# Will this change to a Trainium2 kernel pass its check?

The kernel runs 3 model parts in a row (whispd, granmoe, helium) on the 8 cores of one Trainium2 chip. It is written with Tile and Bass and kept as a source tree under src/, which a build step joins into one file. The check builds it, runs it in the instruction-level simulator with the race detector on, and compares the outputs with a reference. The source before the change passes.

## The change

~~~diff
--- a/src/granmoe/loads.py
+++ b/src/granmoe/loads.py
@@ -19,5 +19,6 @@
         rows, step = k.ins["granmoe_w_down"][e].rearrange("(p c) n -> p c n", c=4), 1 if (e, "wd") in TRICKLE else 4
         for c in range(0, 4, step):
             out.append(Load(f"wd{e}.{c}", getattr(k.t, f"wd{e}")[:, c : c + step, :], rows[:, c : c + step, :], (), step == 1))
-    return out
+    early = next(i for i, load in enumerate(out) if load.name.startswith("wg2"))
+    return out[:early], out[early:]
 
--- a/src/helium/attend.py
+++ b/src/helium/attend.py
@@ -8,24 +8,24 @@
 from src.helium.qkv import sparse
 def scores(k):
     t = k.t
-    wait(k, k.pe, ("hel.dve", 4), ("hel.act", 5))
+    wait(k, k.pe, ("hel.dve", 5), ("hel.act", 5))
     out = k.ps[2][0:PAIRS, 0:KEYS]
     chain(k.pe, out, [(t.q_sparse[:, PAIRS * b : PAIRS * b + PAIRS], t.keys_t[:, b, 0:KEYS]) for b in range(B)], opens=True).then_inc(k.sem("hel.pe"), 1)
 def soft(k):
     t, d, out = k.t, k.sem("hel.dve"), k.ps[2][0:PAIRS, 0:KEYS]
     wait(k, k.dve, ("hel.pe", 7))
     softmax.negated_max(k.dve, t.hel_max[:], out).then_inc(d, 1)
-    wait(k, k.act, ("hel.dve", 5))
+    wait(k, k.act, ("hel.dve", 6))
     k.act.activation(out=t.weights[:], in_=out, func=FN.Exp, bias=t.hel_max[:, 0:1], accum_out=t.hel_sum[:]).then_inc(k.sem("hel.act"), 1)
     wait(k, k.dve, ("hel.act", 6))
     k.dve.reciprocal(out=t.hel_sum[:], in_=t.hel_sum[:]).then_inc(d, 1)
-    k.dve.wait_ge(d, 6)
+    k.dve.wait_ge(d, 7)
     k.dve.tensor_scalar(out=t.shares[:], in0=t.weights[:], scalar1=t.hel_sum[:, 0:1], scalar2=None, op0=MUL).then_inc(d, 1)
-    k.dve.wait_ge(d, 7)
+    k.dve.wait_ge(d, 8)
     k.dve.tensor_scalar(out=t.newest[:], in0=t.batch[:], scalar1=t.weights[:, E : E + 1], scalar2=t.hel_sum[:, 0:1], op0=MUL, op1=MUL).then_inc(d, 1)
 def turned(k):
     t = k.t
-    wait(k, k.pe, ("hel.dve", 8), ("hel.act", 3))
+    wait(k, k.pe, ("hel.dve", 9), ("hel.act", 3))
     turn(k.pe, [(k.pb[3][:, 0:PAIRS], t.shares[:, 0:E]), (k.pb[3][0:B, PAIRS : 2 * PAIRS], t.newest[:])], t.ident).then_inc(k.sem("hel.pe"), 1)
     wait(k, k.dve, ("hel.pe", 8))
     k.dve.tensor_copy(out=sparse(t.p_sparse), in_=k.pb[3][:, 0:PAIRS].rearrange("s (g b) -> s b g", g=2)[:, 0:B, :]).then_inc(k.sem("hel.dve"), 1)
@@ -33,17 +33,17 @@
 def mix(k, index):
     t = k.t
     need(k, k.pe, index, "v_cache")
-    wait(k, k.pe, ("hel.dve", 10))
+    wait(k, k.pe, ("hel.dve", 11))
     out = k.ps[4][0:PAIRS, 0:E]
     pairs = [(t.p_sparse[:, PAIRS * b : PAIRS * b + PAIRS], t.v_cache[:, b, :]) for b in range(B)]
     chain(k.pe, out, pairs + [(t.newest_t[:], t.qkv[:, 3 * E : 4 * E])], opens=True).then_inc(k.sem("hel.pe"), 1)
     wait(k, k.dve, ("hel.pe", 9))
     for g in range(2):
         k.dve.tensor_copy(out=t.mix_h[:, E * g : E * g + E], in_=out[32 * g : 32 * g + B, :]).then_inc(k.sem("hel.dve"), 1)
-    wait(k, k.pe, ("hel.dve", 12))
+    wait(k, k.pe, ("hel.dve", 13))
     turn(k.pe, [(k.pb[5][0:16, B * j : B * j + B], t.mix_h[:, j:256:16]) for j in range(16)], t.ident).then_inc(k.sem("hel.pe"), 1)
     wait(k, k.dve, ("hel.pe", 10))
     k.dve.tensor_copy(out=t.mix_ht[:], in_=k.pb[5][0:16, 0 : 16 * B]).then_inc(k.sem("hel.dve"), 1)
-    wait(k, k.pool, ("hel.dve", 13))
+    wait(k, k.pool, ("hel.dve", 14))
     exchange.gather(k, "mix_h", t.mix_hall[:].rearrange("p j b -> p (j b)"), t.mix_ht[:], "R e c -> S (R e) c")
 
--- a/src/helium/cache.py
+++ b/src/helium/cache.py
@@ -26,7 +26,7 @@
         dve.scalar_tensor_tensor(out=t.turn_all[:, out], in0=t.ident[:, src], scalar=t.turn_by[:, 2:3], in1=t.turned_cos[:, out], op0=MUL, op1=ADD).then_inc(d, 1)
 def keys(k, n, index):
     t, bank = k.t, k.pb[5 + n]
-    need(k, k.pe, index, "k_cache")
+    need(k, k.pe, index, f"k_cache.{n}")
     turn(k.pe, [(bank[:, E * i : E * i + E], t.k_cache[:, GROUP * n + i, :]) for i in range(GROUP)], t.ident).then_inc(k.sem("cache.turned"), 1)
     engine = k.act if n == 1 else k.dve
     wait(k, engine, ("cache.turned", n + 1), ("mlp.down", 2))
--- a/src/helium/fold.py
+++ /dev/null
@@ -1,18 +0,0 @@
-from src.common.kinds import ADD, FN, MUL
-from src.common.order import wait
-from src.common.stream import need
-from src.helium.config import CHUNKS
-def chunk(k, c, index):
-    t = k.t
-    if c == 0:
-        for h in (0, 1):
-            for n in ("q", "k", "v"):
-                for engine in (k.act, k.dve):
-                    need(k, engine, index, f"w{n}_h.{h}")
-        wait(k, k.act, ("rot.dve", 1))
-    wait(k, k.act, ("fold.dve", max(c - 1, 0)))
-    second = t.second[:, c % 2, :]
-    k.act.activation(out=second, in_=t.wqkv[:, CHUNKS + c, :], func=FN.Copy, scale=t.hel_gain[:, CHUNKS + c : CHUNKS + c + 1]).then_inc(k.sem("fold.act"), 1)
-    wait(k, k.dve, ("fold.act", c + 1), ("rot.dve", 1))
-    k.dve.scalar_tensor_tensor(out=t.wqkv[:, c, :], in0=t.wqkv[:, c, :], scalar=t.hel_gain[:, c : c + 1], in1=second, op0=MUL, op1=ADD).then_inc(k.sem("fold.dve"), 1)
-
--- a/src/helium/loads.py
+++ b/src/helium/loads.py
@@ -1,5 +1,6 @@
 from src.common.stream import Load
-READ = (("moe.turned", 2),)
+READ_OUT = (("heads.pe", 2), ("cq.pe", 1))
+READ_OUT2 = (("heads2.pe", 2),)
 def vectors(k):
     t = k.t
     rows = [(t.hel_gain_in[:].rearrange("p (h c) -> p h c", h=2), k.ins["helium_g_a"].rearrange("(h p c) -> p h c", h=2, c=8))]
@@ -7,17 +8,16 @@
         src = k.ins["helium_" + name].rearrange("o i -> i o")
         rows += [(out[odd:128:2, :], src) for odd in (0, 1)]
     return rows
+def cached_keys(k):
+    src = k.ins["helium_k_past"].rearrange("b o s e -> s (b o) e")
+    return [Load(f"k_cache.{n}", k.t.k_cache[:, 8 * n : 8 * n + 8, :], src[:, 8 * n : 8 * n + 8, :], READ_OUT + READ_OUT2, True) for n in range(3)]
 def weights(k):
-    t = k.t
-    wqkv = t.wqkv[:].rearrange("p (h c) n -> p h c n", h=2)
-    proj = lambda name: k.ins["helium_w_" + name].rearrange("(h p c) n -> p h c n", h=2, c=8)
-    cache = lambda name: k.ins[f"helium_{name}_past"].rearrange("b o s e -> s (b o) e")
-    out = []
-    for name, lo, hi in (("q", 0, 256), ("k", 256, 384), ("v", 384, 512)):
-        for h in range(2):
-            out.append(Load(f"w{name}_h.{h}", wqkv[:, h, :, lo:hi], proj(name)[:, h], READ))
-    out.append(Load("k_cache", t.k_cache[:], cache("k"), READ))
-    out.append(Load("v_cache", t.v_cache[:], cache("v"), READ))
-    out.append(Load("woh", t.woh[:], k.ins["helium_w_o"].rearrange("(p j) n -> p j n", j=16), READ))
+    t, out = k.t, []
+    for name in ("q", "k", "v"):
+        src = k.ins["helium_w_" + name].rearrange("(h p c) n -> p h c n", h=2, c=8)
+        dst = getattr(t, f"w{name}_h")[:].rearrange("p (h c) n -> p h c n", h=2)
+        out.append(Load(f"w{name}_h", dst, src, READ_OUT))
+    out.append(Load("v_cache", t.v_cache[:], k.ins["helium_v_past"].rearrange("b o s e -> s (b o) e"), READ_OUT2))
+    out.append(Load("woh", t.woh[:], k.ins["helium_w_o"].rearrange("(p j) n -> p j n", j=16), READ_OUT))
     return out
 
--- a/src/helium/output.py
+++ b/src/helium/output.py
@@ -6,7 +6,7 @@
 from src.helium.config import B
 def residual(k):
     t = k.t
-    wait(k, k.pe, ("hel.dve", 4))
+    wait(k, k.pe, ("hel.dve", 5))
     chain(k.pe, k.ps[6][0:B, 0:256], [(t.ident[0:B, 0:B], t.x2[:, ds(k.at.pe_column, 256)])], opens=True)
 def emit(k, index):
     t = k.t
@@ -15,6 +15,6 @@
     chain(k.pe, k.ps[6][0:B, 0:256], [(t.mix_hall[:, j, :], t.woh[:, j, :]) for j in range(16)]).then_inc(k.sem("hel.pe"), 1)
     wait(k, k.dve, ("hel.pe", 11))
     k.dve.tensor_copy(out=t.y_own[:], in_=k.ps[6][0:B, 0:256]).then_inc(k.sem("hel.dve"), 1)
-    wait(k, k.pool, ("hel.dve", 14))
+    wait(k, k.pool, ("hel.dve", 15))
     exchange.to_root(k, "y2", lambda rank: (t.y2[:, rank, :], t.y_own[:]))
 
--- a/src/helium/plan.py
+++ b/src/helium/plan.py
@@ -3,7 +3,9 @@
 from src.granmoe import plan as before
 from src.whispd import plan as whispd
 STREAM, _ = lay("stream", 0, [
-    ("wqkv", [128, 16, 512], BF16),
+    ("wq_h", [128, 16, 256], BF16),
+    ("wk_h", [128, 16, 128], BF16),
+    ("wv_h", [128, 16, 128], BF16),
     ("woh", [128, 16, 256], BF16),
     ("k_cache", [128, 24, 128], BF16),
     ("v_cache", [128, 24, 128], BF16),
@@ -28,7 +30,7 @@
     ("turn_all", [128, 128], BF16),
 ])
 LOW, LOW_END = lay("state", before.LOW_END, [
-    ("h_h", [128, 8, 24], BF16),
+    ("h_h", [128, 16, 24], BF16),
     ("squares", [128, 192], BF16),
     ("hel_rstd", [24, 1], F32),
     ("qkv", [24, 512], BF16),
@@ -40,7 +42,6 @@
     ("newest", [64, 24], BF16),
     ("newest_t", [24, 64], BF16),
 ])
-FAR, _ = lay("state", whispd.STATE_END, [("second", [128, 2, 512], BF16)])
 assert LOW_END <= whispd.AT["keys_c"]
-PLACES = STREAM + CONSTS + LOW + FAR
+PLACES = STREAM + CONSTS + LOW
 
--- a/src/helium/qkv.py
+++ b/src/helium/qkv.py
@@ -1,14 +1,19 @@
 from src.common.kinds import FN, MUL
 from src.common.matmul import chain
 from src.common.order import wait
+from src.common.stream import need
 from src.common.transpose import turn
 from src.helium import tokens
 from src.helium.config import B, CHUNKS, E, SCALE, STEP
-def project(k):
+def project(k, index):
     t, pe = k.t, k.pe
-    wait(k, pe, ("hel.dve", 1), ("fold.dve", CHUNKS))
-    for c in range(CHUNKS):
-        last = pe.matmul(k.ps[4][0:B, :], lhsT=t.h_h[:, c, :], rhs=t.wqkv[:, c, :], start=c == 0, stop=c == CHUNKS - 1, skip_group_check=True)
+    parts = ((t.wq_h, 0, 256), (t.wk_h, 256, 384), (t.wv_h, 384, 512))
+    for s in range(2 * CHUNKS):
+        wait(k, pe, ("hel.dve", s // CHUNKS + 1))
+        for n, (w, lo, hi) in enumerate(parts):
+            if s == 0:
+                need(k, pe, index, ("wq_h", "wk_h", "wv_h")[n])
+            last = pe.matmul(k.ps[4][0:B, lo:hi], lhsT=t.h_h[:, s, :], rhs=w[:, s, :], start=s == 0 and n == 0, stop=s == 2 * CHUNKS - 1, skip_group_check=True)
     last.then_inc(k.sem("hel.pe"), 1)
     tokens.factor(k)
     wait(k, k.dve, ("hel.pe", 2), ("hel.act", 3))
@@ -17,11 +22,11 @@
     return tensor[:].rearrange("p (b x) -> p b x", x=STEP)[:, :, 0:33:32]
 def rotate(k):
     t, pe = k.t, k.pe
-    wait(k, pe, ("hel.dve", 2), ("cache.copied_dve", 2), ("cache.copied", 1))
+    wait(k, pe, ("hel.dve", 3), ("cache.copied_dve", 2), ("cache.copied", 1))
     turn(pe, [(k.pb[5][:, B * i : B * i + B], t.qkv[:, E * i : E * i + E]) for i in range(3)], t.ident).then_inc(k.sem("hel.pe"), 1)
     wait(k, k.dve, ("hel.pe", 4))
     k.dve.tensor_copy(out=t.qk_t[:], in_=k.pb[5][:, 0 : 3 * B]).then_inc(k.sem("hel.dve"), 1)
-    wait(k, pe, ("hel.dve", 3), ("rot.dve", 8))
+    wait(k, pe, ("hel.dve", 4), ("rot.dve", 8))
     chain(pe, k.ps[6][:, 0:B], [(t.turn_all[:], t.qk_t[:, 0:B])], opens=True).then_inc(k.sem("hel.pe"), 1)
     chain(pe, k.ps[7][:, 0 : 2 * B], [(t.turn_all[:], t.qk_t[:, B : 3 * B])], opens=True).then_inc(k.sem("hel.pe"), 1)
     wait(k, k.dve, ("hel.pe", 5), ("cache.zero", 2))
--- a/src/helium/tokens.py
+++ b/src/helium/tokens.py
@@ -1,5 +1,5 @@
 from src.common import exchange
-from src.common.kinds import FN
+from src.common.kinds import FN, MUL
 from src.common.matmul import chain
 from src.common.order import wait
 from src.common.transpose import turn
@@ -9,8 +9,13 @@
     exchange.landed(k, k.pe, "x2")
     turn(k.pe, [(k.pb[2][:, B * c : B * c + B], t.x2[:, c:1024:CHUNKS]) for c in range(CHUNKS)], t.ident).then_inc(k.sem("hel.pe"), 1)
     wait(k, k.dve, ("hel.pe", 1))
-    k.dve.tensor_copy(out=t.h_h[:], in_=k.pb[2][:, 0 : CHUNKS * B].rearrange("p (c b) -> p c b", c=CHUNKS)).then_inc(k.sem("hel.dve"), 1)
-    wait(k, k.act, ("hel.dve", 1))
+    x = k.pb[2][:, 0 : CHUNKS * B].rearrange("p (c b) -> p c b", c=CHUNKS)
+    wait(k, k.dve, ("rot.dve", 1))
+    for h in range(2):
+        some = slice(CHUNKS * h, CHUNKS * h + CHUNKS)
+        gain = t.hel_gain[:, some].rearrange("p (c o) -> p c o", o=1).broadcast_to([128, CHUNKS, B])
+        k.dve.tensor_tensor(out=t.h_h[:, some, :], in0=x, in1=gain, op=MUL).then_inc(k.sem("hel.dve"), 1)
+    wait(k, k.act, ("hel.dve", 2))
     k.act.activation(out=t.squares[:], in_=k.pb[2][:, 0 : CHUNKS * B], func=FN.Square).then_inc(k.sem("hel.act"), 1)
 def factor(k):
     t = k.t
--- a/src/schedule.py
+++ b/src/schedule.py
@@ -3,13 +3,14 @@
 from src.granmoe import combine, experts
 from src.granmoe import loads as granmoe_loads
 from src.granmoe import tokens as granmoe_tokens
-from src.helium import attend, cache, fold, output
+from src.helium import attend, cache, output
 from src.helium import loads as helium_loads
 from src.helium import qkv as helium_qkv
 from src.helium import tokens as helium_tokens
 from src.whispd import biases, cross_attn, cross_kv, cross_q, handover, loads, mlp, norms, out_proj, qkv, self_attn
 def emit(k):
-    every = loads.weights(k) + granmoe_loads.weights(k) + helium_loads.weights(k)
+    early, late = granmoe_loads.weights(k)
+    every = loads.weights(k) + early + helium_loads.cached_keys(k) + late + helium_loads.weights(k)
     index = {load.name: i for i, load in enumerate(every)}
     enter(k, every)
     whispd(k, index)
@@ -88,7 +89,9 @@
     cache.rotation(k)
     cache.zeros(k)
     exchange.blank_elsewhere(k, k.t.y0_rest, k.t.y1, k.t.y2)
-    warm.spin(k, 60, bank=4)
+    for n in range(3):
+        cache.keys(k, n, index)
+    warm.spin(k, 16, bank=4)
     granmoe_tokens.turned(k)
     granmoe_tokens.factor(k)
     tables.silu(k)
@@ -97,19 +100,13 @@
     combine.part(k)
 def helium(k, index):
     tables.logs(k)
-    warm.spin(k, 20, bank=3)
+    warm.spin(k, 36, bank=3)
     combine.scatter_helium(k)
-    for n in range(3):
-        cache.keys(k, n, index)
-    for c in range(4):
-        fold.chunk(k, c, index)
     combine.gather_helium(k)
-    for c in range(4, 8):
-        fold.chunk(k, c, index)
-    warm.spin(k, 20, bank=4)
+    warm.spin(k, 36, bank=4)
     helium_tokens.emit(k)
     combine.scattered(k)
-    helium_qkv.project(k)
+    helium_qkv.project(k, index)
     helium_qkv.rotate(k)
     attend.scores(k)
     attend.soft(k)
--- a/src/whispd/loads.py
+++ b/src/whispd/loads.py
@@ -21,7 +21,7 @@
     w, src, n = getattr(k.t, dst), k.ins["whispd_" + name].rearrange("(p c) n -> p c n", c=6), 6 // pieces
     return [Load(f"{dst}.{i}", w[:, n * i : n * i + n, :], src[:, n * i : n * i + n, :], after if i == 0 else (), trickle) for i in range(pieces)]
 def weights(k):
-    mem = k.ins["whispd_mem"].rearrange("(i p) d -> p i d", p=128)
+    mem = k.ins["whispd_mem"].rearrange("(p i) d -> p i d", p=128)
     down = k.ins["whispd_w_down"].rearrange("(m p) n -> p m n", p=128)
     mem = [Load(f"mem.{a}", k.t.mem[:, a:b, :], mem[:, a:b, :]) for a, b in ((0, 1), (1, 3), (3, 6))]
     heads = (("heads", 32), ("heads.left", 32))
~~~

## Review

Nothing has been read yet beyond the change itself, which moves the Helium weights, key cache and gain folding, and takes Load and need from src/common/stream.py. This look asks how the loads are queued, what the after tuple of a Load makes the queue wait for, and what need waits for.

~~~text
$ cat -n src/common/stream.py | sed -n '1,20p'
1	RING, TRICKLE = 8, 3
2	class Load:
3	    def __init__(self, name, dst, src, after=(), trickle=False):
4	        self.name, self.dst, self.src, self.after, self.trickle = name, dst, src, after, trickle
5	def slot(k, i):
6	    return k.sem(f"stream.{i % RING}")
7	def complete(k, engine, i):
8	    engine.wait_ge(slot(k, i), 16 * (i // RING + 1))
9	def issue(k, loads):
10	    for i, load in enumerate(loads):
11	        for name, count in load.after:
12	            k.sp.wait_ge(k.sem(name), count)
13	        ahead = i - (TRICKLE if load.trickle else RING)
14	        if ahead >= 0:
15	            complete(k, k.sp, ahead)
16	        if load.trickle and i >= RING:
17	            complete(k, k.sp, i - RING)
18	        k.sp.dma_start(out=load.dst, in_=load.src).then_inc(slot(k, i), 16)
19	def need(k, engine, index, name):
20	    complete(k, engine, index[name])
~~~

In the stream, a load waits its after tuple, then load i-3 if trickle, and load i-8. This look asks what src/schedule.py orders in rows 80 to 131, around the moved cache.keys.

~~~text
$ cat -n src/schedule.py | sed -n '80,131p'
80	    tables.gelu(k)
81	    mlp.up(k, index)
82	    mlp.quarter(k)
83	    tables.logs(k)
84	    mlp.down(k, index)
85	    handover.emit(k)
86	def granmoe(k, index):
87	    granmoe_tokens.gain(k)
88	    cache.rotation(k)
89	    cache.zeros(k)
90	    exchange.blank_elsewhere(k, k.t.y0_rest, k.t.y1, k.t.y2)
91	    warm.spin(k, 60, bank=4)
92	    granmoe_tokens.turned(k)
93	    granmoe_tokens.factor(k)
94	    tables.silu(k)
95	    granmoe_tokens.eighth(k)
96	    experts.emit(k, index)
97	    combine.part(k)
98	def helium(k, index):
99	    tables.logs(k)
100	    warm.spin(k, 20, bank=3)
101	    combine.scatter_helium(k)
102	    for n in range(3):
103	        cache.keys(k, n, index)
104	    for c in range(4):
105	        fold.chunk(k, c, index)
106	    combine.gather_helium(k)
107	    for c in range(4, 8):
108	        fold.chunk(k, c, index)
109	    warm.spin(k, 20, bank=4)
110	    helium_tokens.emit(k)
111	    combine.scattered(k)
112	    helium_qkv.project(k)
113	    helium_qkv.rotate(k)
114	    attend.scores(k)
115	    attend.soft(k)
116	    combine.output(k)
117	    warm.spin(k, 16, bank=4)
118	    attend.turned(k)
119	    attend.mix(k, index)
120	    output.residual(k)
121	    warm.spin(k, 30, bank=7)
122	    output.emit(k, index)
123	def settle(k):
124	    exchange.landed(k, k.pool, "meet")
125	    sent = {"meet": 16, "heads": 32, "kv.in0": 16, "kv.in1": 16, "heads2": 32, "slices": 32, "x2_in": 16, "x2": 16, "y1_in": 16, "mix_h": 16, "y1": 8}
126	    exchange.left(k, k.pool, *sent.items())
127	    exchange.left_by_some(k, "y0", 64, handover.READERS)
128	    exchange.left_by_some(k, "y0_rest", 8, handover.OTHERS)
129	    exchange.at_root(k, ("y0_rest", 24), ("y1", 64))
130	    exchange.left(k, k.pool, ("y2", 8))
131	    exchange.at_root(k, ("y2", 64))
~~~

Order of rows 80 to 131 of the schedule is known; memory placement is not. This look asks which tensors src/whispd/plan.py places, and at what offsets, in the stream area that the new Helium weights now occupy earlier.

~~~text
$ cat -n src/whispd/plan.py | sed -n '1,62p'
1	from src.common import plan as shared
2	from src.common.arena import lay
3	from src.common.kinds import BF16, F32
4	STREAM, _ = lay("stream", 0, [
5	    ("wq", [128, 6, 192], BF16),
6	    ("wk", [128, 6, 192], BF16),
7	    ("wv", [128, 6, 192], BF16),
8	    ("mem", [128, 6, 768], BF16),
9	    ("wck", [128, 6, 192], BF16),
10	    ("wcv", [128, 6, 192], BF16),
11	    ("wo", [128, 6, 768], BF16),
12	    ("wcq", [128, 6, 192], BF16),
13	    ("wco", [128, 6, 768], BF16),
14	    ("wup", [128, 6, 768], BF16),
15	    ("wdown", [128, 6, 768], BF16),
16	])
17	CONSTS, CONSTS_END = lay("consts", shared.END, [
18	    ("rows", [1, 4224], BF16),
19	    ("gains_in", [128, 36], BF16),
20	    ("gains", [128, 36], F32),
21	    ("k_bias", [128, 2, 3], F32),
22	    ("v_bias", [128, 2, 192], BF16),
23	])
24	STATE, STATE_END = lay("state", 0, [
25	    ("x", [96, 2, 768], BF16),
26	    ("xn", [96, 2, 768], BF16),
27	    ("h_t", [128, 6, 192], BF16),
28	    ("ln_stats", [96, 2, 2, 6], F32),
29	    ("ln_mean", [96, 2, 2], F32),
30	    ("ln_rstd", [96, 2], F32),
31	    ("ln_shift", [96, 1], F32),
32	    ("neg", [96, 3], BF16),
33	    ("neg9", [96, 9], F32),
34	    ("inverse", [96, 3], F32),
35	    ("queries", [65, 3, 96], BF16),
36	    ("keys", [65, 3, 192], BF16),
37	    ("values", [96, 2, 3, 65], BF16),
38	    ("probs", [96, 2, 288], BF16),
39	    ("mixed", [96, 192], BF16),
40	    ("mix_t", [32, 576], BF16),
41	    ("mix_all", [128, 6, 96], BF16),
42	    ("queries_c", [65, 3, 96], BF16),
43	    ("keys_c", [65, 12, 3, 128], BF16),
44	    ("values_c", [128, 12, 3, 65], BF16),
45	    ("mem_t", [128, 2, 6, 128], BF16),
46	    ("mix_t2", [32, 576], BF16),
47	    ("mix_all2", [128, 6, 96], BF16),
48	    ("slices", [96, 768], BF16),
49	    ("y0", [128, 768], BF16),
50	])
51	AT = {name: at for name, _, _, _, at in STATE}
52	OVER_X, _ = lay("state", AT["x"], [("probs_c", [128, 3, 12, 96], BF16)])
53	OVER_PROBS, _ = lay("state", AT["x"], [("quarter_x", [96, 768], F32)])
54	OVER_KEYS, _ = lay("state", AT["keys_c"], [
55	    ("hid_t", [128, 6, 96], BF16),
56	    ("part", [96, 768], BF16),
57	])
58	OWN, OVER_END = lay("state", AT["keys_c"] + 7680, [("own", [24, 768], BF16)])
59	AT |= {name: at for name, _, _, _, at in OVER_KEYS}
60	assert OVER_END <= AT["values_c"]
61	OVER_MEM, _ = lay("state", AT["mem_t"] + 1536, [("y0_rest", [64, 768], BF16)])
62	PLACES = STREAM + CONSTS + STATE + OWN + OVER_MEM + OVER_X + OVER_PROBS + OVER_KEYS
~~~

The hazards are PSUM banks 5 to 7 and stream bytes 0 to 43104. This look asks what cache.keys writes and waits for.

~~~text
$ cat -n src/helium/cache.py | sed -n '1,34p'
1	from src.common.kinds import ADD, FREE, MUL
2	from src.common.order import wait
3	from src.common.stream import need
4	from src.common.transpose import turn
5	from src.helium.config import E
6	GROUP = 8
7	def zeros(k):
8	    wait(k, k.pool, ("mlp.down", 2))
9	    for i, tensor in enumerate((k.t.q_sparse, k.t.p_sparse)):
10	        wait(k, k.pool, ("cache.zero", i))
11	        k.pool.memset(tensor[:], 0.0).then_inc(k.sem("cache.zero"), 1)
12	def rotation(k):
13	    t, dve, d = k.t, k.dve, k.sem("rot.dve")
14	    even, odd = slice(0, 127, 2), slice(1, 128, 2)
15	    wait(k, dve, ("vec.helium", 80))
16	    dve.tensor_copy(out=t.hel_gain[:], in_=t.hel_gain_in[:]).then_inc(d, 1)
17	    dve.tensor_reduce(out=t.turn_by[:, 0:1], in_=t.ident[:, even], axis=FREE, op=ADD).then_inc(d, 1)
18	    dve.tensor_copy(out=t.turn_by[:, 3:4], in_=t.cos_in[:]).then_inc(d, 1)
19	    dve.wait_ge(d, 3)
20	    dve.tensor_scalar(out=t.turn_by[:, 1:2], in0=t.turn_by[:, 0:1], scalar1=2.0, scalar2=-1.0, op0=MUL, op1=ADD).then_inc(d, 1)
21	    dve.wait_ge(d, 4)
22	    dve.tensor_tensor(out=t.turn_by[:, 2:3], in0=t.turn_by[:, 1:2], in1=t.sin_in[:], op=MUL).then_inc(d, 1)
23	    dve.tensor_scalar(out=t.turned_cos[:], in0=t.ident[:], scalar1=t.turn_by[:, 3:4], scalar2=None, op0=MUL).then_inc(d, 1)
24	    dve.wait_ge(d, 6)
25	    for out, src in ((even, odd), (odd, even)):
26	        dve.scalar_tensor_tensor(out=t.turn_all[:, out], in0=t.ident[:, src], scalar=t.turn_by[:, 2:3], in1=t.turned_cos[:, out], op0=MUL, op1=ADD).then_inc(d, 1)
27	def keys(k, n, index):
28	    t, bank = k.t, k.pb[5 + n]
29	    need(k, k.pe, index, "k_cache")
30	    turn(k.pe, [(bank[:, E * i : E * i + E], t.k_cache[:, GROUP * n + i, :]) for i in range(GROUP)], t.ident).then_inc(k.sem("cache.turned"), 1)
31	    engine = k.act if n == 1 else k.dve
32	    wait(k, engine, ("cache.turned", n + 1), ("mlp.down", 2))
33	    copy = engine.copy if n == 1 else engine.tensor_copy
34	    copy(out=t.keys_t[:, GROUP * n : GROUP * n + GROUP, 0:E], in_=bank[:, :].rearrange("e (b s) -> e b s", b=GROUP)).then_inc(k.sem("cache.copied" if n == 1 else "cache.copied_dve"), 1)
~~~

The plans give offsets where wq_h to wv_h end at 16384, woh at 24576, k_cache at 30720 and v_cache at 36864. This look asks which banks and waits src/whispd/mlp.py uses just ahead of the moved key transposes.

~~~text
$ cat -n src/whispd/mlp.py | sed -n '1,47p'
1	from src.common import exchange
2	from src.common.kinds import ADD, FN
3	from src.common.matmul import chain, row
4	from src.common.order import wait
5	from src.common.prenorm import ORDER, ready
6	from src.common.stream import need
7	from src.whispd.config import B_DOWN, B_UP, ROWS
8	from src.whispd.out_proj import HALVES
9	def seed(k):
10	    t = k.t
11	    for m in range(6):
12	        row(k.pe, _hidden(k, m), t.rows[0:1, B_UP + 128 * m : B_UP + 128 * m + 128], t.ones[0:1, 0:96], opens=m % 3 == 0)
13	    for bank, lo, hi in HALVES:
14	        row(k.pe, k.ps[6 + bank][0:ROWS, 0 : hi - lo], t.quarter[0:1, 0:96], t.rows[0:1, B_DOWN + lo : B_DOWN + hi], opens=True)
15	def _hidden(k, m):
16	    return k.ps[4 + m // 3][:, m % 3 * 96 : m % 3 * 96 + 96]
17	def up(k, index):
18	    t = k.t
19	    for i in (3, 4, 5):
20	        need(k, k.pe, index, f"wup.{i}")
21	    for m in range(6):
22	        for c in ORDER:
23	            if m == 0:
24	                ready(k, k.pe, "ln_m", c)
25	            last = chain(k.pe, _hidden(k, m), [(t.wup[:, c, 128 * m : 128 * m + 128], t.h_t[:, c, 0:96])])
26	        if m % 3 == 2:
27	            last.then_inc(k.sem("mlp.up"), 1)
28	    exchange.left(k, k.act, ("kv.in0", 16), ("kv.in1", 16))
29	    for i in range(2):
30	        wait(k, k.act, ("mlp.up", i + 1))
31	        k.act.activation(out=t.hid_t[:, 3 * i : 3 * i + 3, :], in_=k.ps[4 + i][:, 0:288].rearrange("f (m q) -> f m q", m=3), func=FN.Gelu_apprx_tanh).then_inc(k.sem("mlp.act"), 1)
32	def quarter(k):
33	    wait(k, k.act, ("ln_m.dve", 5), ("ln_m.act", 3))
34	    for bank, lo, hi in HALVES:
35	        k.act.mul(k.t.quarter_x[:, lo:hi], k.ps[bank][0:ROWS, 0 : hi - lo], 0.25).then_inc(k.sem("mlp.quarter"), 1)
36	def down(k, index):
37	    t = k.t
38	    for i in range(2):
39	        need(k, k.pe, index, f"wdown.{i}")
40	    for bank, lo, hi in HALVES:
41	        for m in range(6):
42	            wait(k, k.pe, ("mlp.act", m // 3 + 1))
43	            last = chain(k.pe, k.ps[6 + bank][0:ROWS, 0 : hi - lo], [(t.hid_t[:, m, :], t.wdown[:, m, lo:hi])])
44	        last.then_inc(k.sem("mlp.down"), 1)
45	    for bank, lo, hi in HALVES:
46	        wait(k, k.dve, ("mlp.down", bank + 1), ("mlp.quarter", bank + 1))
47	        k.dve.tensor_tensor(out=t.part[:, lo:hi], in0=k.ps[6 + bank][0:ROWS, 0 : hi - lo], in1=t.quarter_x[:, lo:hi], op=ADD).then_inc(k.sem("mlp.part"), 1)
~~~

The schedule shows experts.emit now following the key transposes. This look asks which PSUM banks src/granmoe/experts.py opens and whether its PE wait covers the copies of keys out of banks 5 to 7.

~~~text
$ cat -n src/granmoe/experts.py | sed -n '1,61p'
1	from src.common import exchange
2	from src.common.kinds import FN, MUL
3	from src.common.matmul import chain
4	from src.common.order import wait
5	from src.common.stream import need
6	from src.common.transpose import turn
7	from src.granmoe import tokens
8	from src.granmoe.config import EXPERTS
9	from src.granmoe.loads import TRICKLE
10	def block(e, matrix, slot):
11	    return slot // 2 * 2 if (e, matrix) in TRICKLE else (0, 0, 2, 2, 2, 2, 6, 6)[slot]
12	def products(k, e, slots, index):
13	    t, ring, order = k.t, e % 2, tokens.ORDER
14	    seen = {(w, block(e, w, slot)) for w in ("wg", "wu") for slot in order[: order.index(slots[0])]}
15	    for slot in slots:
16	        if e == 0:
17	            tokens.ready(k, k.pe, slot)
18	        for w, bank, done, used in (("wg", 4, "moe.g", "moe.silu"), ("wu", 6, "moe.u", "moe.hid")):
19	            if slot == order[0] and e >= 2:
20	                wait(k, k.pe, (used, e - 1))
21	            if (w, block(e, w, slot)) not in seen:
22	                need(k, k.pe, index, f"{w}{e}.{block(e, w, slot)}")
23	                seen.add((w, block(e, w, slot)))
24	            last = k.pe.matmul(k.ps[bank + ring][:, :], lhsT=t.h_m[:, slot, :], rhs=getattr(t, f"{w}{e}")[:, slot, :], start=slot == order[0], stop=slot == order[-1], skip_group_check=True)
25	            if slot == order[-1]:
26	                last.then_inc(k.sem(done), 1)
27	def hidden(k, e):
28	    t, ring = k.t, e % 2
29	    wait(k, k.act, ("moe.g", e + 1), ("moe.hid", max(e - 1, 0)), ("moe.rs", 2))
30	    k.act.activation(out=t.silu[:, ring, :], in_=k.ps[4 + ring][:, :], func=FN.Silu, scale=t.moe_rstd[:, 0:1]).then_inc(k.sem("moe.silu"), 1)
31	    wait(k, k.dve, ("moe.u", e + 1), ("moe.silu", e + 1), ("moe.t", max(e - 1, 0)), ("moe.gated", 1))
32	    k.dve.scalar_tensor_tensor(out=t.hidden[:, ring, :], in0=k.ps[6 + ring][:, :], scalar=t.gated[:, e : e + 1], in1=t.silu[:, ring, :], op0=MUL, op1=MUL).then_inc(k.sem("moe.hid"), 1)
33	def turned(k, e):
34	    t, ring = k.t, e % 2
35	    wait(k, k.pe, ("moe.hid", e + 1), ("moe.hid_t", max(e - 1, 0)))
36	    turn(k.pe, [(k.pb[2 + ring][:, 128 * c : 128 * c + 128], t.hidden[:, ring, c:512:4]) for c in range(4)], t.ident).then_inc(k.sem("moe.t"), 1)
37	    wait(k, k.dve, ("moe.t", e + 1))
38	    if e == 0:
39	        exchange.left(k, k.dve, ("slices", 32), ("heads", 32), ("heads2", 32))
40	    k.dve.tensor_copy(out=t.hidden_t[:, ring], in_=k.pb[2 + ring][:, 0:512].rearrange("f (c t) -> f c t", c=4)).then_inc(k.sem("moe.hid_t"), 1)
41	def down(k, e, index):
42	    t = k.t
43	    for c in range(4) if (e, "wd") in TRICKLE else (0,):
44	        need(k, k.pe, index, f"wd{e}.{c}")
45	    wait(k, k.pe, ("moe.hid_t", e + 1))
46	    for n in (0, 1):
47	        last = chain(k.pe, k.ps[n][:, :], [(t.hidden_t[:, e % 2, c, :], getattr(t, f"wd{e}")[:, c, 512 * n : 512 * n + 512]) for c in range(4)], opens=e == 0)
48	        if e == EXPERTS - 1:
49	            last.then_inc(k.sem("moe.y"), 1)
50	def emit(k, index):
51	    order = tokens.ORDER
52	    products(k, 0, order, index)
53	    hidden(k, 0)
54	    for e in range(1, EXPERTS):
55	        products(k, e, order[:5], index)
56	        turned(k, e - 1)
57	        products(k, e, order[5:], index)
58	        hidden(k, e)
59	        down(k, e - 1, index)
60	    turned(k, EXPERTS - 1)
61	    down(k, EXPERTS - 1, index)
~~~

The schedule shows granmoe_tokens.turned, factor and eighth after the moved key transposes. This look asks which banks and waits src/granmoe/tokens.py holds, and what moe.turned stood for.

~~~text
$ cat -n src/granmoe/tokens.py | sed -n '1,49p'
1	from src.common import exchange
2	from src.common.kinds import ADD, FN, MUL
3	from src.common.order import wait
4	from src.common.transpose import turn
5	from src.granmoe.config import CHUNKS, D, EPS
6	LO, HI = (0, 6, 1, 7, 2), (3, 4, 5)
7	ORDER = (0, 3, 6, 1, 4, 7, 5, 2)
8	def ready(k, engine, slot):
9	    name, done = ("moe.lo", LO) if slot in LO else ("moe.hi", HI)
10	    wait(k, engine, (name, done.index(slot) + 1))
11	def gain(k):
12	    wait(k, k.dve, ("vec.granmoe", 64))
13	    k.dve.tensor_copy(out=k.t.moe_gain[:], in_=k.t.moe_gain_in[:]).then_inc(k.sem("moe.gain"), 1)
14	def turned(k):
15	    t = k.t
16	    exchange.landed(k, k.pe, "y0", 48)
17	    wait(k, k.pe, ("hand.act", 1), ("hand.dve", 1))
18	    for part in (0, 1):
19	        blocks = []
20	        for i, (_, first, step) in enumerate(CHUNKS[3 * part : 3 * part + 3]):
21	            blocks.append((k.pb[2 + part][:, 128 * i : 128 * i + 128], t.y0[:, first : first + 127 * step + 1 : step]))
22	        turn(k.pe, blocks, t.ident).then_inc(k.sem("moe.turned"), 1)
23	    wait(k, k.dve, ("moe.turned", 1), ("moe.gain", 1))
24	    for slot in LO:
25	        src = k.pb[2][:, 128 * (slot % 6) : 128 * (slot % 6) + 128]
26	        k.dve.tensor_scalar(out=t.h_m[:, slot, :], in0=src, scalar1=t.moe_gain[:, slot : slot + 1], scalar2=None, op0=MUL).then_inc(k.sem("moe.lo"), 1)
27	    wait(k, k.act, ("moe.turned", 2), ("moe.gain", 1))
28	    for slot in HI:
29	        src = k.pb[3][:, 128 * (slot - 3) : 128 * (slot - 3) + 128]
30	        k.act.activation(out=t.h_m[:, slot, :], in_=src, func=FN.Copy, scale=t.moe_gain[:, slot : slot + 1]).then_inc(k.sem("moe.hi"), 1)
31	def factor(k):
32	    t = k.t
33	    k.act.activation(out=t.scratch[:], in_=t.y0[:], func=FN.Square, accum_out=t.moe_squares[:, 0:1]).then_inc(k.sem("moe.sq"), 1)
34	    twice = t.y0[:, 0:256]
35	    k.dve.scalar_tensor_tensor(out=t.hidden[:, 0, 0:256], in0=twice, scalar=1.0, in1=twice, op0=MUL, op1=MUL, accum_out=t.moe_squares[:, 1:2]).then_inc(k.sem("moe.st"), 1)
36	    wait(k, k.dve, ("moe.sq", 1), ("moe.st", 1))
37	    k.dve.tensor_tensor(out=t.moe_sum[:], in0=t.moe_squares[:, 0:1], in1=t.moe_squares[:, 1:2], op=ADD).then_inc(k.sem("moe.st"), 1)
38	    wait(k, k.act, ("moe.st", 2))
39	    k.act.activation(out=t.moe_rstd[:], in_=t.moe_sum[:], func=FN.Ln, scale=1.0 / D, bias=EPS).then_inc(k.sem("moe.rs"), 1)
40	    wait(k, k.act, ("moe.rs", 1))
41	    k.act.activation(out=t.moe_rstd[:], in_=t.moe_rstd[:], func=FN.Exp, scale=-0.5).then_inc(k.sem("moe.rs"), 1)
42	    wait(k, k.dve, ("moe.rs", 2))
43	    k.dve.tensor_scalar(out=t.gated[:], in0=t.gates[:], scalar1=t.moe_rstd[:, 0:1], scalar2=None, op0=MUL).then_inc(k.sem("moe.gated"), 1)
44	def eighth(k):
45	    t = k.t
46	    exchange.landed(k, k.pool, "y0", 48)
47	    for i, (lo, n) in enumerate(((0, 768), (768, 256))):
48	        wait(k, k.pool, ("moe.eighth", i))
49	        k.pool.tensor_scalar(out=t.eighth[:, lo : lo + n], in0=t.y0[:, 0:n], scalar1=0.125, scalar2=None, op0=MUL).then_inc(k.sem("moe.eighth"), 1)
~~~

The stream order puts k_cache behind heads.pe, cq.pe and heads2.pe. This look asks where src/whispd/out_proj.py increments heads.pe and heads2.pe and which weights have been read by then.

~~~text
$ cat -n src/whispd/out_proj.py | sed -n '1,31p'
1	from src.common import exchange
2	from src.common.kinds import ds
3	from src.common.matmul import chain, row
4	from src.common.order import wait
5	from src.common.stream import need
6	from src.whispd.config import B_CO, B_O, ROWS
7	HALVES = ((0, 0, 512), (1, 512, 768))
8	def seed_x(k, index):
9	    need(k, k.pe, index, "x")
10	    wait(k, k.pe, ("vec.cross", 64))
11	    x = k.t.x[:].rearrange("q p d -> q (p d)")
12	    for bank, lo, hi in HALVES:
13	        out = k.ps[bank][0:ROWS, 0 : hi - lo]
14	        chain(k.pe, out, [(k.t.ident[0:ROWS, 0:ROWS], x[:, ds(k.at.pe_half + lo, hi - lo)])], opens=True)
15	        row(k.pe, out, k.t.ones[0:1, 0:96], k.t.rows[0:1, B_O + lo : B_O + hi])
16	def seed_bias(k):
17	    wait(k, k.pe, ("vec.mlp", 80), ("ln_c.dve", 5), ("ln_c.act", 3))
18	    for bank, lo, hi in HALVES:
19	        row(k.pe, k.ps[bank][0:ROWS, 0 : hi - lo], k.t.ones[0:1, 0:96], k.t.rows[0:1, B_CO + lo : B_CO + hi])
20	def gather(k, name, src, out, after):
21	    wait(k, k.pool, after)
22	    exchange.within_half(k, name, lambda g, member: (out[32 * g : 32 * g + 32].rearrange("p j q -> p (j q)"), src[:]))
23	def project(k, name, index, weights, pieces, mixed):
24	    w = getattr(k.t, weights)
25	    for i in range(max(pieces - 3, 0), pieces):
26	        need(k, k.pe, index, f"{weights}.{i}")
27	    exchange.landed(k, k.pe, name, 32)
28	    for bank, lo, hi in HALVES:
29	        chain(k.pe, k.ps[bank][0:ROWS, 0 : hi - lo], [(mixed[:, j, :], w[:, j, lo:hi]) for j in range(6)]).then_inc(k.sem(name + ".pe"), 1)
30	def residual(k, name):
31	    return [(k.ps[bank][0:ROWS, 0 : hi - lo], lo, [(name + ".pe", bank + 1)]) for bank, lo, hi in HALVES]
~~~

This look asks where the uses of cq.pe, moe.turned and the other .pe counts stand in src.

~~~text
$ grep -rnE 'hel\.dve|hel\.act|fold\.|moe\.turned|heads\.pe|heads2\.pe|cq\.pe|cache\.|rot\.dve|\.pe"' src
src/schedule.py:88:    cache.rotation(k)
src/schedule.py:89:    cache.zeros(k)
src/schedule.py:103:        cache.keys(k, n, index)
src/schedule.py:105:        fold.chunk(k, c, index)
src/schedule.py:108:        fold.chunk(k, c, index)
src/common/prenorm.py:43:                last.then_inc(k.sem(name + ".pe"), 1)
src/common/prenorm.py:44:    k.dve.wait_ge(k.sem(name + ".pe"), 1)
src/common/prenorm.py:48:    k.act.wait_ge(k.sem(name + ".pe"), 2)
src/whispd/cross_q.py:19:    last.then_inc(k.sem("cq.pe"), 1)
src/whispd/cross_q.py:20:    k.act.wait_ge(k.sem("cq.pe"), 1)
src/whispd/cross_kv.py:19:    wait(k, k.act, ("kv.turned", i + 1), ("kv.pe", max(i - 1, 0)))
src/whispd/cross_kv.py:30:    chain(k.pe, ps[:, 256:448], [(mem_t[:, c, :], t.wcv[:, c, :]) for c in range(6)]).then_inc(k.sem("kv.pe"), 1)
src/whispd/cross_kv.py:33:    wait(k, k.dve, ("kv.pe", i + 1))
src/whispd/handover.py:24:        chain(k.pe, k.ps[2 + bank][0:OWN, 0 : hi - lo], [(t.fold24[:], t.slices[:, lo:hi])], opens=True).then_inc(k.sem("hand.pe"), 1)
src/whispd/handover.py:25:    wait(k, k.act, ("hand.pe", 1))
src/whispd/handover.py:27:    wait(k, k.dve, ("hand.pe", 2))
src/whispd/biases.py:11:    row(k.pe, bank[:, 0:192], ones[0:1, 0:128], t.rows[0:1, first_v : first_v + 192], opens=True).then_inc(k.sem("bias.pe"), 1)
src/whispd/biases.py:12:    wait(k, k.dve, ("bias.pe", n + 1))
src/whispd/self_attn.py:18:        last.then_inc(k.sem("self.pe"), 1)
src/whispd/self_attn.py:21:    done, dve = k.sem("self.pe"), k.sem("self.dve")
src/whispd/self_attn.py:34:    done = k.sem("self.pe")
src/whispd/self_attn.py:48:    done = k.sem("self.pe")
src/whispd/self_attn.py:59:    t, done = k.t, k.sem("self.pe")
src/whispd/out_proj.py:29:        chain(k.pe, k.ps[bank][0:ROWS, 0 : hi - lo], [(mixed[:, j, :], w[:, j, lo:hi]) for j in range(6)]).then_inc(k.sem(name + ".pe"), 1)
src/whispd/out_proj.py:31:    return [(k.ps[bank][0:ROWS, 0 : hi - lo], lo, [(name + ".pe", bank + 1)]) for bank, lo, hi in HALVES]
src/whispd/qkv.py:15:    done = k.sem("qkv.pe")
src/whispd/qkv.py:30:    k.act.wait_ge(k.sem("qkv.pe"), 1)
src/whispd/qkv.py:35:    wait(k, k.dve, ("qkv.pe", 2), ("bias.dve", 6))
src/whispd/qkv.py:37:    k.dve.wait_ge(k.sem("qkv.pe"), 3)
src/granmoe/tokens.py:22:        turn(k.pe, blocks, t.ident).then_inc(k.sem("moe.turned"), 1)
src/granmoe/tokens.py:23:    wait(k, k.dve, ("moe.turned", 1), ("moe.gain", 1))
src/granmoe/tokens.py:27:    wait(k, k.act, ("moe.turned", 2), ("moe.gain", 1))
src/granmoe/combine.py:20:        chain(k.pe, k.ps[n][0:3, :], [(t.fold3[:], t.x2_in[:, 512 * n : 512 * n + 512])], opens=True).then_inc(k.sem("x2.pe"), 1)
src/granmoe/combine.py:21:    wait(k, k.act, ("x2.pe", 1))
src/granmoe/combine.py:23:    wait(k, k.dve, ("x2.pe", 2))
src/granmoe/combine.py:35:        chain(k.pe, k.ps[n][0:16, :], [(t.fold16[:], t.y1_in[:, 512 * n : 512 * n + 512])], opens=True).then_inc(k.sem("y1.pe"), 1)
src/granmoe/combine.py:37:        wait(k, k.act, ("y1.pe", n + 1))
src/helium/tokens.py:10:    turn(k.pe, [(k.pb[2][:, B * c : B * c + B], t.x2[:, c:1024:CHUNKS]) for c in range(CHUNKS)], t.ident).then_inc(k.sem("hel.pe"), 1)
src/helium/tokens.py:11:    wait(k, k.dve, ("hel.pe", 1))
src/helium/tokens.py:12:    k.dve.tensor_copy(out=t.h_h[:], in_=k.pb[2][:, 0 : CHUNKS * B].rearrange("p (c b) -> p c b", c=CHUNKS)).then_inc(k.sem("hel.dve"), 1)
(102 lines in all)
~~~

The stream region now loses its whispd tiles earlier than before. This look asks which lines in the whole of src read or write those tiles: mem, wq, wk, wv, wck, wcv, wo, wcq, wco.

~~~text
$ grep -rnE 't\.(mem|wq|wk|wv|wck|wcv|wo|wcq|wco|wup|wdown|wqkv|second|h_h|k_cache|v_cache)\b|"(wq|wk|wv|wo|wco|wcq|wck|wcv)"' src
src/schedule.py:68:    out_proj.project(k, "heads", index, "wo", 2, t.mix_all)
src/schedule.py:78:    out_proj.project(k, "heads2", index, "wco", 6, t.mix_all2)
src/whispd/cross_q.py:18:            last = chain(k.pe, out, [(t.wcq[:, c, cols], t.h_t[:, c, 0:96])])
src/whispd/cross_kv.py:16:    turn(k.pe, [(k.pb[7][:, c * 128 : c * 128 + 128], t.mem[:, i, c:768:6]) for c in range(6)], t.ident).then_inc(k.sem("kv.turned"), 1)
src/whispd/cross_kv.py:29:        chain(k.pe, out, [(t.wck[:, c, cols], mem_t[:, c, :]) for c in range(6)], opens=n == 0)
src/whispd/cross_kv.py:30:    chain(k.pe, ps[:, 256:448], [(mem_t[:, c, :], t.wcv[:, c, :]) for c in range(6)]).then_inc(k.sem("kv.pe"), 1)
src/whispd/mlp.py:25:            last = chain(k.pe, _hidden(k, m), [(t.wup[:, c, 128 * m : 128 * m + 128], t.h_t[:, c, 0:96])])
src/whispd/mlp.py:43:            last = chain(k.pe, k.ps[6 + bank][0:ROWS, 0 : hi - lo], [(t.hid_t[:, m, :], t.wdown[:, m, lo:hi])])
src/whispd/plan.py:5:    ("wq", [128, 6, 192], BF16),
src/whispd/plan.py:6:    ("wk", [128, 6, 192], BF16),
src/whispd/plan.py:7:    ("wv", [128, 6, 192], BF16),
src/whispd/plan.py:9:    ("wck", [128, 6, 192], BF16),
src/whispd/plan.py:10:    ("wcv", [128, 6, 192], BF16),
src/whispd/plan.py:11:    ("wo", [128, 6, 768], BF16),
src/whispd/plan.py:12:    ("wcq", [128, 6, 192], BF16),
src/whispd/plan.py:13:    ("wco", [128, 6, 768], BF16),
src/whispd/loads.py:26:    mem = [Load(f"mem.{a}", k.t.mem[:, a:b, :], mem[:, a:b, :]) for a, b in ((0, 1), (1, 3), (3, 6))]
src/whispd/loads.py:31:        *_rows(k, "wck", "w_ck"),
src/whispd/loads.py:32:        *_rows(k, "wcv", "w_cv"),
src/whispd/loads.py:34:        *_rows(k, "wq", "w_q"),
src/whispd/loads.py:35:        *_rows(k, "wk", "w_k"),
src/whispd/loads.py:36:        *_rows(k, "wv", "w_v"),
src/whispd/loads.py:37:        *_rows(k, "wo", "w_o", 2),
src/whispd/loads.py:38:        *_rows(k, "wcq", "w_cq"),
src/whispd/loads.py:39:        *_rows(k, "wco", "w_co", 6, trickle=True),
src/whispd/loads.py:41:        *[Load(f"wdown.{i}", k.t.wdown[:, 3 * i : 3 * i + 3, :], down[:, 3 * i : 3 * i + 3, :], heads if i == 0 else ()) for i in range(2)],
src/whispd/qkv.py:17:    for bank, name in ((4, "wq"), (2, "wk")):
src/whispd/qkv.py:25:        last = chain(pe, ps[3][0:ROWS, j * 192 : j * 192 + 192], [(t.h_t[:, c, j * 96 : j * 96 + 96], t.wv[:, c, :]) for c in range(6)], opens=j == 0)
src/helium/tokens.py:12:    k.dve.tensor_copy(out=t.h_h[:], in_=k.pb[2][:, 0 : CHUNKS * B].rearrange("p (c b) -> p c b", c=CHUNKS)).then_inc(k.sem("hel.dve"), 1)
src/helium/fold.py:14:    second = t.second[:, c % 2, :]
src/helium/fold.py:15:    k.act.activation(out=second, in_=t.wqkv[:, CHUNKS + c, :], func=FN.Copy, scale=t.hel_gain[:, CHUNKS + c : CHUNKS + c + 1]).then_inc(k.sem("fold.act"), 1)
src/helium/fold.py:17:    k.dve.scalar_tensor_tensor(out=t.wqkv[:, c, :], in0=t.wqkv[:, c, :], scalar=t.hel_gain[:, c : c + 1], in1=second, op0=MUL, op1=ADD).then_inc(k.sem("fold.dve"), 1)
src/helium/cache.py:30:    turn(k.pe, [(bank[:, E * i : E * i + E], t.k_cache[:, GROUP * n + i, :]) for i in range(GROUP)], t.ident).then_inc(k.sem("cache.turned"), 1)
src/helium/loads.py:12:    wqkv = t.wqkv[:].rearrange("p (h c) n -> p h c n", h=2)
src/helium/loads.py:19:    out.append(Load("k_cache", t.k_cache[:], cache("k"), READ))
src/helium/loads.py:20:    out.append(Load("v_cache", t.v_cache[:], cache("v"), READ))
src/helium/attend.py:38:    pairs = [(t.p_sparse[:, PAIRS * b : PAIRS * b + PAIRS], t.v_cache[:, b, :]) for b in range(B)]
src/helium/qkv.py:11:        last = pe.matmul(k.ps[4][0:B, :], lhsT=t.h_h[:, c, :], rhs=t.wqkv[:, c, :], start=c == 0, stop=c == CHUNKS - 1, skip_group_check=True)
~~~

The lines read so far show a suspect: cache.py line 34 copies bank 6 on ACT, while experts.py line 24 opens bank 6 behind moe.lo, a DVE count. A second is mlp.py line 47 reading banks 6 and 7. This look asks what PE and ACT wait for in src/whispd/handover.py.

~~~text
$ cat -n src/whispd/handover.py | sed -n '1,31p'
1	from src.common import exchange, warm
2	from src.common.matmul import chain
3	from src.common.order import wait
4	from src.whispd.out_proj import HALVES
5	OWN, READ = 24, 128
6	READERS = (0, 1, 2, 3, 4, 5)
7	OTHERS = (5, 6, 7)
8	def _rows(rank, lo, hi):
9	    first = OWN * rank
10	    return max(first, lo), min(first + OWN, hi)
11	def _cut(k, dst, lo, hi):
12	    def of_rank(rank):
13	        a, b = _rows(rank, lo, hi)
14	        return (dst[a - lo : b - lo], k.t.own[a - OWN * rank : b - OWN * rank]) if a < b else None
15	    return of_rank
16	def emit(k):
17	    t = k.t
18	    wait(k, k.pool, ("mlp.part", 2))
19	    exchange.within_half(k, "slices", lambda g, member: (t.slices[OWN * g : OWN * g + OWN], t.part[OWN * member : OWN * member + OWN]))
20	    warm.spin(k, 24, bank=4)
21	    exchange.landed(k, k.pe, "slices", 32)
22	    wait(k, k.pe, ("consts.dve", 7))
23	    for bank, lo, hi in HALVES:
24	        chain(k.pe, k.ps[2 + bank][0:OWN, 0 : hi - lo], [(t.fold24[:], t.slices[:, lo:hi])], opens=True).then_inc(k.sem("hand.pe"), 1)
25	    wait(k, k.act, ("hand.pe", 1))
26	    k.act.copy(out=t.own[:, 0:512], in_=k.ps[2][0:OWN, :]).then_inc(k.sem("hand.act"), 1)
27	    wait(k, k.dve, ("hand.pe", 2))
28	    k.dve.tensor_copy(out=t.own[:, 512:768], in_=k.ps[3][0:OWN, 0:256]).then_inc(k.sem("hand.dve"), 1)
29	    wait(k, k.pool, ("hand.act", 1), ("hand.dve", 1))
30	    exchange.to_all(k, "y0", _cut(k, t.y0, 0, READ))
31	    exchange.to_root(k, "y0_rest", _cut(k, t.y0_rest, READ, 192))
~~~

Handover line 21 makes PE wait for slices, sent by pool after mlp.part. The bank 6 suspect turns on counts that PE waits for before experts.py line 24. This look asks for the complete list over src of cache.copied, moe.lo, moe.hi, moe.gain and k.pe waits on them.

~~~text
$ grep -rnE 'cache\.copied|moe\.(lo|hi|gain|silu)|hand\.(act|dve)|def wait|def send|def spin|def (silu|logs)|engine\.wait_ge' src
src/common/warm.py:1:def spin(k, count, bank=7):
src/common/warm.py:4:def spin_beside(k, count, bank, first):
src/common/stream.py:8:    engine.wait_ge(slot(k, i), 16 * (i // RING + 1))
src/common/tables.py:1:def logs(k):
src/common/tables.py:5:def silu(k):
src/common/order.py:1:def wait(k, engine, *conditions):
src/common/order.py:3:        engine.wait_ge(k.sem(name), count)
src/common/routes.py:8:def send(k, arm, to, engines, out, src, name):
src/common/exchange.py:28:    engine.wait_ge(k.sem(name), count)
src/common/exchange.py:31:        engine.wait_ge(k.sem(name + ".left"), count)
src/common/prenorm.py:59:    engine.wait_ge(k.sem(name + (".lo" if c < 3 else ".hi")), c % 3 + 1)
src/whispd/handover.py:26:    k.act.copy(out=t.own[:, 0:512], in_=k.ps[2][0:OWN, :]).then_inc(k.sem("hand.act"), 1)
src/whispd/handover.py:28:    k.dve.tensor_copy(out=t.own[:, 512:768], in_=k.ps[3][0:OWN, 0:256]).then_inc(k.sem("hand.dve"), 1)
src/whispd/handover.py:29:    wait(k, k.pool, ("hand.act", 1), ("hand.dve", 1))
src/granmoe/tokens.py:9:    name, done = ("moe.lo", LO) if slot in LO else ("moe.hi", HI)
src/granmoe/tokens.py:13:    k.dve.tensor_copy(out=k.t.moe_gain[:], in_=k.t.moe_gain_in[:]).then_inc(k.sem("moe.gain"), 1)
src/granmoe/tokens.py:17:    wait(k, k.pe, ("hand.act", 1), ("hand.dve", 1))
src/granmoe/tokens.py:23:    wait(k, k.dve, ("moe.turned", 1), ("moe.gain", 1))
src/granmoe/tokens.py:26:        k.dve.tensor_scalar(out=t.h_m[:, slot, :], in0=src, scalar1=t.moe_gain[:, slot : slot + 1], scalar2=None, op0=MUL).then_inc(k.sem("moe.lo"), 1)
src/granmoe/tokens.py:27:    wait(k, k.act, ("moe.turned", 2), ("moe.gain", 1))
src/granmoe/tokens.py:30:        k.act.activation(out=t.h_m[:, slot, :], in_=src, func=FN.Copy, scale=t.moe_gain[:, slot : slot + 1]).then_inc(k.sem("moe.hi"), 1)
src/granmoe/experts.py:9:from src.granmoe.loads import TRICKLE
src/granmoe/experts.py:18:        for w, bank, done, used in (("wg", 4, "moe.g", "moe.silu"), ("wu", 6, "moe.u", "moe.hid")):
src/granmoe/experts.py:29:    wait(k, k.act, ("moe.g", e + 1), ("moe.hid", max(e - 1, 0)), ("moe.rs", 2))
src/granmoe/experts.py:30:    k.act.activation(out=t.silu[:, ring, :], in_=k.ps[4 + ring][:, :], func=FN.Silu, scale=t.moe_rstd[:, 0:1]).then_inc(k.sem("moe.silu"), 1)
src/granmoe/experts.py:31:    wait(k, k.dve, ("moe.u", e + 1), ("moe.silu", e + 1), ("moe.t", max(e - 1, 0)), ("moe.gated", 1))
src/granmoe/experts.py:32:    k.dve.scalar_tensor_tensor(out=t.hidden[:, ring, :], in0=k.ps[6 + ring][:, :], scalar=t.gated[:, e : e + 1], in1=t.silu[:, ring, :], op0=MUL, op1=MUL).then_inc(k.sem("moe.hid"), 1)
src/granmoe/experts.py:35:    wait(k, k.pe, ("moe.hid", e + 1), ("moe.hid_t", max(e - 1, 0)))
src/granmoe/experts.py:40:    k.dve.tensor_copy(out=t.hidden_t[:, ring], in_=k.pb[2 + ring][:, 0:512].rearrange("f (c t) -> f c t", c=4)).then_inc(k.sem("moe.hid_t"), 1)
src/granmoe/experts.py:45:    wait(k, k.pe, ("moe.hid_t", e + 1))
src/helium/cache.py:34:    copy(out=t.keys_t[:, GROUP * n : GROUP * n + GROUP, 0:E], in_=bank[:, :].rearrange("e (b s) -> e b s", b=GROUP)).then_inc(k.sem("cache.copied" if n == 1 else "cache.copied_dve"), 1)
src/helium/qkv.py:20:    wait(k, pe, ("hel.dve", 2), ("cache.copied_dve", 2), ("cache.copied", 1))
~~~

The complete grep shows cache.copied awaited at qkv.py line 20 only, and nothing in experts.py or granmoe/tokens.py waits for it. The bank 6 suspect stays unordered. How does the check come out?

## Verdict

1. The change moves cache.keys from after experts.emit to before granmoe_tokens.turned. cache.py line 34 then copies bank 6 (n = 1) on ACT.
2. experts.py line 24 opens bank 6 for expert 0. PE waits there for moe.lo 1 (tokens.py line 9, ORDER starts at slot 0). That is a DVE count (line 26). The DVE copies of banks 5 and 7 precede it in DVE order; the ACT copy of bank 6 does not.
3. PE's other waits from granmoe_tokens.turned up to there, y0 48, hand.act 1, hand.dve 1 and the loads of wg0 and wu0, do not follow that ACT copy. cache.copied is awaited at qkv.py line 20 alone. moe.hi 1, the first later ACT count, guards slot 3, after slot 0 has written bank 6. Before the change the copy came after the experts.
4. Stream bytes 0 to 43104: heads.pe 2, cq.pe 1 and heads2.pe 2 follow the PE reads of wq, wk, wv, mem, wck, wcv, wo, wcq and wco; keys_t waits for mlp.down 2. This hazard is closed.
5. mlp.py line 47 reads banks 6 and 7. PE waits for slices 32, likely with the core's own send after mlp.part 2. This is weighed as likely closed.
6. The unordered PE write against the ACT read of bank 6 weighs most: data race.

Forecast: data race.

## The check

~~~text
tile_stack_whispd_granmoe_helium.py: 45 modules, 1500 lines
E   concourse.bass_interp.WorkerRaceCondition: Worker process crashed during simulation: 2 (exit code 1), 3 (exit code 1)
E   Worker 2 raised bass_rust.PsumBankConflict: PSUM bank conflict (core 1): PE WRITE(banks) and the earlier Activation READ(banks) both use PSUM bank 6, partitions 0-31, and nothing orders them: the earlier instruction is Activation instruction #50 and engine PE is only synchronized with Activation instructions through #49. Two engines may not access one 2048-byte PSUM bank within the same 32-partition quadrant at the same time, reads included and whether or not their bytes overlap (here partitions 0-127 on Activation and 0-127 on PE): the bank is one single-ported RAM per partition and the hardware does not arbitrate. On trn2 the NEFF runs to completion and NRT reports TRAINIUM_NC_ERROR_TYPE_PSUM_COLLISION (NRT_EXEC_COMPLETED_WITH_ERR, code 1004), a colliding read can return corrupted data and a colliding Activation or DVE write is mostly dropped; measured for every pairing of a PE write, an Activation read or write and a DVE read or write in one block, clean across quadrants and across banks. Order the two with a semaphore wait, or put them on different banks. (neuron-cc's schedul
E   Prior Instruction I-21111 : ACT TensorCopy wait:S[mlp.down]>=2 out=[dt.bfloat16@timed_kernel/keys_t_187_set+1040:[[3120, 128], [130, 8], [1, 128]]] in=[dt.bfloat16@banks_set+6144:[[8192, 128], [1, 1024]]]  update:S[cache.copied]++1 layer=timed_kernel
E   Current Instruction I-21182 :  PE Matmult wait:S[stream.5]>=64 out=[dt.float32@banks_set+3072:[[4096, 128], [1, 512]]] in=[dt.bfloat16@timed_kernel/wu0_152_set:[[4096, 128], [1, 512]], dt.bfloat16@timed_kernel/h_m_170_set:[[1024, 128], [1, 128]]] start_tensor_calc=True stop_tensor_calc=False tile_size=(128, 128) tile_position=(0, 0)  layer=timed_kernel
E   Prior READ AP: PhysicalAccessPattern(ap=[[8192, 128], [1, 1024]], offset=6144, dtype=dt.bfloat16, dynamic_ap_info=None, memref='banks', memsetref='banks_set', shape_register=None, bass_ap=None)
E   Current WRITE AP: PhysicalAccessPattern(ap=[[4096, 128], [1, 512]], offset=3072, dtype=dt.float32, dynamic_ap_info=None, memref='banks', memsetref='banks_set', shape_register=None, bass_ap=None)
E   Prior Instruction Traceback:
E     File "test_sim_stack_whispd_granmoe_helium.py", line 1161, in test_tile_stack_whispd_granmoe_helium
E       _rtest()
E     File "test_sim_stack_whispd_granmoe_helium.py", line 867, in test_tile_stack_whispd_granmoe_helium
E       _ret = tile_stack_whispd_granmoe_helium_kernel(tc, ins, outs)
E     File "src/main.py:19, in tile_stack_whispd_granmoe_helium_kernel
E       schedule__emit(k)
E     File "src/schedule.py:17, in schedule__emit
E       schedule__granmoe(k, index)
E     File "src/schedule.py:93, in schedule__granmoe
E       helium_cache__keys(k, n, index)
E     File "src/helium/cache.py:34, in helium_cache__keys
E       copy(out=t.keys_t[:, helium_cache__GROUP * n : helium_cache__GROUP * n + helium_cache__GROUP, 0:helium_config__E], in_=bank[:, :].rearrange("e (b s) -> e b s", b=helium_cache__GROUP)).then_inc(k.sem("cache.copied" if n == 1 else "cache.copied_dve"), 1)
E   Current Instruction Traceback:
E     File "test_sim_stack_whispd_granmoe_helium.py", line 1161, in test_tile_stack_whispd_granmoe_helium
E       _rtest()
E     File "test_sim_stack_whispd_granmoe_helium.py", line 867, in test_tile_stack_whispd_granmoe_helium
E       _ret = tile_stack_whispd_granmoe_helium_kernel(tc, ins, outs)
E     File "src/main.py:19, in tile_stack_whispd_granmoe_helium_kernel
E       schedule__emit(k)
E     File "src/schedule.py:17, in schedule__emit
E       schedule__granmoe(k, index)
E     File "src/schedule.py:99, in schedule__granmoe
E       granmoe_experts__emit(k, index)
E     File "src/granmoe/experts.py:52, in granmoe_experts__emit
E       granmoe_experts__products(k, 0, order, index)
E     File "src/granmoe/experts.py:24, in granmoe_experts__products
E       last = k.pe.matmul(k.ps[bank + ring][:, :], lhsT=t.h_m[:, slot, :], rhs=getattr(t, f"{w}{e}")[:, slot, :], start=slot == order[0], stop=slot == order[-1], skip_group_check=True)
E   (The other workers' errors are in this exception's `raised`, and on stderr.)
1 failed
~~~

## Finding the cause

The check names the ACT read of bank 6 at cache.py line 34 against the PE write at experts.py line 24, core 1. Other orders may have leaned on the moved work. This look asks what waits and banks src/granmoe/combine.py has where the key transposes and folds stood before.

~~~text
$ cat -n src/granmoe/combine.py | sed -n '1,40p'
1	from src.common import exchange
2	from src.common.kinds import ADD, MUL
3	from src.common.matmul import chain
4	from src.common.order import wait
5	from src.granmoe.config import FACTOR
6	def part(k):
7	    t = k.t
8	    for n in (0, 1):
9	        wait(k, k.dve, ("moe.y", n + 1), ("moe.eighth", 2))
10	        cols = slice(512 * n, 512 * n + 512)
11	        k.dve.scalar_tensor_tensor(out=t.part_m[:, cols], in0=k.ps[n][:, :], scalar=FACTOR, in1=t.eighth[:, cols], op0=MUL, op1=ADD).then_inc(k.sem("moe.part"), 1)
12	def scatter_helium(k):
13	    wait(k, k.pool, ("moe.part", 2))
14	    exchange.scatter(k, "x2_in", k.t.x2_in[:], k.t.part_m[1:49:2, :], "R (S i) c -> S (R i) c")
15	def gather_helium(k):
16	    t = k.t
17	    exchange.landed(k, k.pe, "x2_in")
18	    wait(k, k.pe, ("moe.part", 2))
19	    for n in (0, 1):
20	        chain(k.pe, k.ps[n][0:3, :], [(t.fold3[:], t.x2_in[:, 512 * n : 512 * n + 512])], opens=True).then_inc(k.sem("x2.pe"), 1)
21	    wait(k, k.act, ("x2.pe", 1))
22	    k.act.copy(out=t.x2_own[:, 0:512], in_=k.ps[0][0:3, :]).then_inc(k.sem("x2.act"), 1)
23	    wait(k, k.dve, ("x2.pe", 2))
24	    k.dve.tensor_copy(out=t.x2_own[:, 512:1024], in_=k.ps[1][0:3, :]).then_inc(k.sem("x2.dve"), 1)
25	    wait(k, k.pool, ("x2.act", 1), ("x2.dve", 1))
26	    exchange.gather(k, "x2", t.x2[:], t.x2_own[:], "R i c -> S (R i) c")
27	def scattered(k):
28	    exchange.landed(k, k.pool, "x2")
29	    exchange.scatter(k, "y1_in", k.t.y1_in[:], k.t.part_m[:], "R (S i) c -> S (R i) c")
30	def output(k):
31	    t = k.t
32	    exchange.landed(k, k.pe, "y1_in")
33	    wait(k, k.pe, ("x2.act", 1), ("x2.dve", 1))
34	    for n in (0, 1):
35	        chain(k.pe, k.ps[n][0:16, :], [(t.fold16[:], t.y1_in[:, 512 * n : 512 * n + 512])], opens=True).then_inc(k.sem("y1.pe"), 1)
36	    for n in (0, 1):
37	        wait(k, k.act, ("y1.pe", n + 1))
38	        k.act.copy(out=t.y1_own[:, 512 * n : 512 * n + 512], in_=k.ps[n][0:16, :]).then_inc(k.sem("y1.act"), 1)
39	    wait(k, k.pool, ("y1.act", 2))
40	    exchange.to_root(k, "y1", lambda rank: (t.y1[16 * rank : 16 * rank + 16], t.y1_own[:]))
~~~

The changed token step follows the gather and no longer has folds before it. This look asks what the changed src/helium/tokens.py waits for on each engine and which banks it uses.

~~~text
$ cat -n src/helium/tokens.py | sed -n '1,30p'
1	from src.common import exchange
2	from src.common.kinds import FN, MUL
3	from src.common.matmul import chain
4	from src.common.order import wait
5	from src.common.transpose import turn
6	from src.helium.config import B, CHUNKS, EPS
7	def emit(k):
8	    t = k.t
9	    exchange.landed(k, k.pe, "x2")
10	    turn(k.pe, [(k.pb[2][:, B * c : B * c + B], t.x2[:, c:1024:CHUNKS]) for c in range(CHUNKS)], t.ident).then_inc(k.sem("hel.pe"), 1)
11	    wait(k, k.dve, ("hel.pe", 1))
12	    x = k.pb[2][:, 0 : CHUNKS * B].rearrange("p (c b) -> p c b", c=CHUNKS)
13	    wait(k, k.dve, ("rot.dve", 1))
14	    for h in range(2):
15	        some = slice(CHUNKS * h, CHUNKS * h + CHUNKS)
16	        gain = t.hel_gain[:, some].rearrange("p (c o) -> p c o", o=1).broadcast_to([128, CHUNKS, B])
17	        k.dve.tensor_tensor(out=t.h_h[:, some, :], in0=x, in1=gain, op=MUL).then_inc(k.sem("hel.dve"), 1)
18	    wait(k, k.act, ("hel.dve", 2))
19	    k.act.activation(out=t.squares[:], in_=k.pb[2][:, 0 : CHUNKS * B], func=FN.Square).then_inc(k.sem("hel.act"), 1)
20	def factor(k):
21	    t = k.t
22	    wait(k, k.pe, ("hel.act", 1))
23	    out = k.ps[3][0:B, 0:1]
24	    chain(k.pe, out, [(t.squares[:, B * c : B * c + B], t.ones_col[:]) for c in range(CHUNKS)], opens=True).then_inc(k.sem("hel.pe"), 1)
25	    wait(k, k.act, ("hel.pe", 3))
26	    k.act.activation(out=t.hel_rstd[:], in_=out, func=FN.Ln, scale=1.0 / (128 * CHUNKS), bias=EPS).then_inc(k.sem("hel.act"), 1)
27	    wait(k, k.act, ("hel.act", 2))
28	    k.act.activation(out=t.hel_rstd[:], in_=t.hel_rstd[:], func=FN.Exp, scale=-0.5).then_inc(k.sem("hel.act"), 1)
~~~

The changed projection reads h_h in sixteen steps. This look asks whether the changed src/helium/qkv.py orders its banks and counts after the fold waits went.

~~~text
$ cat -n src/helium/qkv.py | sed -n '1,40p'
1	from src.common.kinds import FN, MUL
2	from src.common.matmul import chain
3	from src.common.order import wait
4	from src.common.stream import need
5	from src.common.transpose import turn
6	from src.helium import tokens
7	from src.helium.config import B, CHUNKS, E, SCALE, STEP
8	def project(k, index):
9	    t, pe = k.t, k.pe
10	    parts = ((t.wq_h, 0, 256), (t.wk_h, 256, 384), (t.wv_h, 384, 512))
11	    for s in range(2 * CHUNKS):
12	        wait(k, pe, ("hel.dve", s // CHUNKS + 1))
13	        for n, (w, lo, hi) in enumerate(parts):
14	            if s == 0:
15	                need(k, pe, index, ("wq_h", "wk_h", "wv_h")[n])
16	            last = pe.matmul(k.ps[4][0:B, lo:hi], lhsT=t.h_h[:, s, :], rhs=w[:, s, :], start=s == 0 and n == 0, stop=s == 2 * CHUNKS - 1, skip_group_check=True)
17	    last.then_inc(k.sem("hel.pe"), 1)
18	    tokens.factor(k)
19	    wait(k, k.dve, ("hel.pe", 2), ("hel.act", 3))
20	    k.dve.tensor_scalar(out=t.qkv[:], in0=k.ps[4][0:B, :], scalar1=t.hel_rstd[:, 0:1], scalar2=None, op0=MUL).then_inc(k.sem("hel.dve"), 1)
21	def sparse(tensor):
22	    return tensor[:].rearrange("p (b x) -> p b x", x=STEP)[:, :, 0:33:32]
23	def rotate(k):
24	    t, pe = k.t, k.pe
25	    wait(k, pe, ("hel.dve", 3), ("cache.copied_dve", 2), ("cache.copied", 1))
26	    turn(pe, [(k.pb[5][:, B * i : B * i + B], t.qkv[:, E * i : E * i + E]) for i in range(3)], t.ident).then_inc(k.sem("hel.pe"), 1)
27	    wait(k, k.dve, ("hel.pe", 4))
28	    k.dve.tensor_copy(out=t.qk_t[:], in_=k.pb[5][:, 0 : 3 * B]).then_inc(k.sem("hel.dve"), 1)
29	    wait(k, pe, ("hel.dve", 4), ("rot.dve", 8))
30	    chain(pe, k.ps[6][:, 0:B], [(t.turn_all[:], t.qk_t[:, 0:B])], opens=True).then_inc(k.sem("hel.pe"), 1)
31	    chain(pe, k.ps[7][:, 0 : 2 * B], [(t.turn_all[:], t.qk_t[:, B : 3 * B])], opens=True).then_inc(k.sem("hel.pe"), 1)
32	    wait(k, k.dve, ("hel.pe", 5), ("cache.zero", 2))
33	    k.dve.tensor_scalar(out=sparse(t.q_sparse)[:, :, 0], in0=k.ps[6][:, 0:B], scalar1=SCALE, scalar2=None, op0=MUL).then_inc(k.sem("hel.dve"), 1)
34	    wait(k, k.act, ("hel.pe", 6), ("cache.zero", 2))
35	    k.act.activation(out=sparse(t.q_sparse)[:, :, 1], in_=k.ps[7][:, 0:B], func=FN.Copy, scale=SCALE).then_inc(k.sem("hel.act"), 1)
36	    k.act.copy(out=t.keys_t[:, :, E], in_=k.ps[7][:, B : 2 * B]).then_inc(k.sem("hel.act"), 1)
~~~

The printed failure names core 1 in worker 2 alone. This look asks whether check.log holds any other kind of conflict, with another bank or other engines, from the second crashed worker.

~~~text
$ grep -rnE 'PsumBankConflict|RaceCondition|SemaphoreRace|PSUM bank [0-9]|core [0-9]\)' check.log
137:E   concourse.bass_interp.WorkerRaceCondition: Worker process crashed during simulation: 2 (exit code 1), 3 (exit code 1)
138:E   Worker 2 raised bass_rust.PsumBankConflict: PSUM bank conflict (core 1): PE WRITE(banks) and the earlier Activation READ(banks) both use PSUM bank 6, partitions 0-31, and nothing orders them: the earlier instruction is Activation instruction #50 and engine PE is only synchronized with Activation instructions th
~~~

The lines found in check.log name the pair on bank 6 for core 1 and no other kind; the error of worker 3 is not among them. In the lines read, PE waits for moe.part 2 before gather_helium writes banks 0 and 1, for hel.act 1 before factor writes bank 3 and for hel.dve 1 before project writes bank 4; ACT waits for hel.dve 2 before it reads bank 2. Does one PE wait for the ACT copy cure bank 6?

The message names PE writing bank 6 at experts.py line 24 against the earlier ACT read of bank 6 at cache.py line 34 (keys, n = 1), with PE synchronized with ACT through instruction 49 only, one short of the copy, 50. The change moved cache.keys ahead of the experts in schedule.py, so the copy now precedes the first wu product of expert 0. That product waits for moe.lo 1, a DVE count that does not follow the ACT copy, and for its load on stream.5. The first moe.hi count, which would follow it, guards slot 3, after slot 0 has written. cache.copied was awaited at qkv.py alone.

~~~diff
--- a/src/granmoe/experts.py
+++ b/src/granmoe/experts.py
@@ -15,6 +15,8 @@
     for slot in slots:
         if e == 0:
             tokens.ready(k, k.pe, slot)
+            if slot == order[0]:
+                wait(k, k.pe, ("cache.copied", 1))
         for w, bank, done, used in (("wg", 4, "moe.g", "moe.silu"), ("wu", 6, "moe.u", "moe.hid")):
             if slot == order[0] and e >= 2:
                 wait(k, k.pe, (used, e - 1))
~~~

The kernel likely passes. PE then follows the ACT copy before it opens bank 6, and the DVE copies of banks 5 and 7 precede moe.lo 1 in DVE order. No cycle is expected, since the copy's own waits, cache.turned 2 and mlp.down 2, are both for work earlier on PE, and the waits ahead of it on ACT are for work before the new PE wait too.

~~~text
tile_stack_whispd_granmoe_helium.py: 45 modules, 1502 lines
Relative error of output 0 in the simulator: 4.667e-03
Relative error of output 1 in the simulator: 5.050e-03
Relative error of output 2 in the simulator: 5.989e-03
1 passed
~~~

## Why

The change moved cache.keys in src/schedule.py ahead of experts.emit. For n = 1, src/helium/cache.py line 34 copies PSUM bank 6 into keys_t on ACT. In src/granmoe/experts.py line 24, PE then opened the same bank for wu0 at slot 0, after moe.lo 1, a DVE count that does not follow that copy; moe.hi 1, an ACT count that does, guarded slot 3. The check raised PsumBankConflict on this pair for core 1. With a PE wait for cache.copied 1 at slot 0 as the sole further edit, the kernel passed.

In the source before the change and in the version that passed, PE waited for cache.copied 1 between ACT's copy of bank 6 and PE's next write there; in the version that failed, that wait came after the write.

Read before the verdict: src/common/stream.py:1-20, src/schedule.py:80-131, src/whispd/plan.py:1-62, src/helium/cache.py:1-34, src/whispd/mlp.py:1-47, src/granmoe/experts.py:1-61, src/granmoe/tokens.py:1-49, src/whispd/out_proj.py:1-31, src/whispd/handover.py:1-31.
